# Will this change to a Trainium2 kernel pass its check?

The kernel runs 3 model parts in a row (aimv2, helium, llama1b) on the 8 cores of one Trainium2 chip. It is written with Tile and Bass and kept as a source tree under src/, which a build step joins into one file. The check builds it, runs it in the instruction-level simulator with the race detector on, and compares the outputs with a reference. The source before the change passes.

## The change

~~~diff
--- a/src/helium/loads.py
+++ b/src/helium/loads.py
@@ -6,15 +6,15 @@
     loads = []
     for w, at, n, name in ((wq, 0, HEADS * P, "q"), (wkv, 0, P, "k"), (wkv, PAIR * P, P, "v")):
         src = k.ins[f"helium_w_{name}"][first : first + 1024, :].rearrange("(p m u) c -> p m (u c)", p=P, u=PAIR)
-        loads.append((w, w[:, :, at : at + PAIR * n], src))
+        loads.append([(w, w[:, :, at + i : at + i + P], src[:, :, i : i + P]) for i in range(0, PAIR * n, P)])
     return loads
 def angles(k, b):
     return [(raw, raw[:], k.ins[name][:, :].rearrange("(p t) c -> p t c", p=P)) for raw, name in ((b.cosn, "helium_cos"), (b.sinn, "helium_sin"))]
 def load_front(k, b, after):
     low, high = rows(k, b, 0), rows(k, b, 1)
-    k.stream.load("load_helium", [*angles(k, b), low[0], high[0], *low[1:]], after=after)
+    k.stream.load("load_helium", [*angles(k, b), *low[0], *high[0], *low[1], *low[2]], after=after)
 def load_rest(k, b, after):
-    k.stream.load("load_helium_r", rows(k, b, 1)[1:], after=after)
+    k.stream.load("load_helium_r", sum(rows(k, b, 1)[1:], []), after=after)
 def load_back(k, b, after):
     src = k.ins["helium_w_o"][:, :].rearrange("(k p) c -> p k c", p=P)
     k.stream.load("load_helium_o", pieces(b.wo, b.wo[:], src, 8), after=after)
~~~

## Review

The diff splits the q, k and v weight loads of src/helium/loads.py into pieces of P columns. This search asks where the stream's load function, the pieces helper and the load names load_helium, load_helium_r and load_helium_o stand in src/.

~~~text
$ grep -rnE 'load_helium|def load\b|def pieces|load_front|load_rest|load_back|class .*Stream|\.stream\b' src
src/aimv2/loads.py:10:    k.stream.load("load_gains", [gains.load(k, "entry"), gains.load(k, "first")], queue="scalar")
src/aimv2/loads.py:11:    k.stream.load("load_entry", rows + weights)
src/aimv2/loads.py:18:    k.stream.load("load_mlp", [
src/schedule.py:78:        (project, a, 3), (send_x1, a, 3), (send_mix, a, 0), (h_loads.load_front, b, [a.x1s[3]]), gain(act, a.wu, range(2, 4)), (warm, 7, 1),
src/schedule.py:81:        (turn, a, 1), (down, a, 1, dve, act), (send_down, a, 1), (h_loads.load_rest, b, [a.dns[1]]),
src/schedule.py:97:        (sq, a, b, 0, act), (h_loads.load_back, b, [a.zR[0]]), (l_loads.load_queries, c, [a.zR[0]]),
src/schedule.py:105:        (h_project.run, a, b, 0), (l_loads.load_front, c, [b.mixb[0]]), (l_enter.send, b, c), (l_qkv.tables, c, 4),
src/schedule.py:111:        (l_loads.load_cache, c, "k", [0, 1], [c.xR, a.ys[3]]), (l_loads.load_cache, c, "v", [0, 1], [c.xR]), (l_loads.load_back, c, [c.xR]), (l_enter.turn, c), (l_enter.gain, c),
src/common/gains.py:20:def load(k, name):
src/common/core.py:4:from src.common.stream import Stream
src/common/core.py:12:        self.stream = Stream(tc)
src/common/stream.py:2:class Stream:
src/common/stream.py:7:    def load(self, name, loads, queue="sync", after=(), cap=None):
src/common/stream.py:19:def pieces(tensor, dst, src, step):
src/build.py:158:def load(name):
src/llama1b/loads.py:1:from src.common.stream import pieces
src/llama1b/loads.py:8:    k.stream.load("load_cache", [both[i] for i in halves], after=after)
src/llama1b/loads.py:12:    k.stream.load("load_llama1b", [(c.wq, c.wq[:], together(k.ins["llama1b_w_q"][:, :]))], after=after, cap=1024)
src/llama1b/loads.py:14:    k.stream.load("load_llama1b_a", [(c.angles, c.angles[:, i, :], k.ins[f"llama1b_{name}"][0:1, :]) for i, name in enumerate(("cos", "sin"))])
src/llama1b/loads.py:15:def load_front(k, c, after):
src/llama1b/loads.py:17:    k.stream.load("load_llama1b", loads, after=after, cap=512)
src/llama1b/loads.py:18:def load_back(k, c, after):
src/llama1b/loads.py:20:    k.stream.load("load_llama1b_o", pieces(c.wo, c.wo[:], src, 8), after=after)
src/helium/loads.py:1:from src.common.stream import pieces
src/helium/loads.py:13:def load_front(k, b, after):
src/helium/loads.py:15:    k.stream.load("load_helium", [*angles(k, b), low[0], high[0], *low[1:]], after=after)
src/helium/loads.py:16:def load_rest(k, b, after):
src/helium/loads.py:17:    k.stream.load("load_helium_r", rows(k, b, 1)[1:], after=after)
src/helium/loads.py:18:def load_back(k, b, after):
src/helium/loads.py:20:    k.stream.load("load_helium_o", pieces(b.wo, b.wo[:], src, 8), after=after)
~~~

The load function and pieces stand in src/common/stream.py at lines 7 and 19, and schedule.py calls load_front at line 78 and load_rest at line 81. This read asks how a load list becomes DMAs, semaphores and waits.

~~~text
$ cat -n src/common/stream.py | sed -n '1,40p'
1	RING = 12
2	class Stream:
3	    def __init__(self, tc):
4	        self.tc, self.nc = tc, tc.nc
5	        self.ring = [tc.alloc_semaphore(f"load{i}") for i in range(RING)]
6	        self.next = 0
7	    def load(self, name, loads, queue="sync", after=(), cap=None):
8	        done, count, engine = {}, {}, getattr(self.nc, queue)
9	        with self.tc.tile_critical(name=name, done=done):
10	            if after:
11	                engine.keepalive_nop([engine.lower_ap(t[:]) for t in after])
12	                done[self.ring[self.next % RING], 16] = [t[:] for t in after]
13	            for tensor, dst, src in loads:
14	                i = self.next % RING
15	                self.next += 1
16	                count[i] = count.get(i, 0) + 16
17	                engine.dma_start(dst, src, **({"max_dma_last_dim": cap} if cap else {})).then_inc(self.ring[i], 16)
18	                done.setdefault((self.ring[i], count[i]), []).append(tensor[:])
19	def pieces(tensor, dst, src, step):
20	    n = dst.shape[1]
21	    return [(tensor, dst[:, i : min(i + step, n)], src[:, i : min(i + step, n)]) for i in range(0, n, step)]
~~~

The same search placed the changed functions in src/helium/loads.py. This read asks what the source layout is, and whether the new column slices match the old ones.

~~~text
$ cat -n src/helium/loads.py | sed -n '1,21p'
1	from src.common.stream import pieces
2	from src.common.types import P
3	from src.helium.config import HEADS, PAIR
4	def rows(k, b, half):
5	    (wq, wkv), first = ((b.wq, b.wkv), 0) if half == 0 else ((b.tq, b.tkv), 1024)
6	    loads = []
7	    for w, at, n, name in ((wq, 0, HEADS * P, "q"), (wkv, 0, P, "k"), (wkv, PAIR * P, P, "v")):
8	        src = k.ins[f"helium_w_{name}"][first : first + 1024, :].rearrange("(p m u) c -> p m (u c)", p=P, u=PAIR)
9	        loads.append((w, w[:, :, at : at + PAIR * n], src))
10	    return loads
11	def angles(k, b):
12	    return [(raw, raw[:], k.ins[name][:, :].rearrange("(p t) c -> p t c", p=P)) for raw, name in ((b.cosn, "helium_cos"), (b.sinn, "helium_sin"))]
13	def load_front(k, b, after):
14	    low, high = rows(k, b, 0), rows(k, b, 1)
15	    k.stream.load("load_helium", [*angles(k, b), low[0], high[0], *low[1:]], after=after)
16	def load_rest(k, b, after):
17	    k.stream.load("load_helium_r", rows(k, b, 1)[1:], after=after)
18	def load_back(k, b, after):
19	    src = k.ins["helium_w_o"][:, :].rearrange("(k p) c -> p k c", p=P)
20	    k.stream.load("load_helium_o", pieces(b.wo, b.wo[:], src, 8), after=after)
~~~

The split slices start at at+i and i with width P, so they cover the former range if n is a multiple of P; stream.py line 16 adds 16 per load, and a load list longer than RING = 12 reuses a semaphore. This search asks for the values of HEADS, PAIR and P and for the declarations of the target tiles.

~~~text
$ grep -rnE '\bHEADS\b.*=|\bPAIR\b.*=|^P\b|\bwq\b|\bwkv\b|\btq\b|\btkv\b|cosn|sinn' src
src/aimv2/plan.py:24:HEADS = {
src/outputs.py:28:    early = a.mixR + a.x1R + a.dnR + a.zR + b.mixa + b.mixb + [c.xR, c.mixR, *c.kc, c.vc, c.wo, c.wq, c.wkv, b.wo]
src/common/types.py:8:P = 128
src/llama1b/mix.py:37:            inst = nc.tensor.matmul(mix[32 * q : 32 * q + HEADS, block(g)], weights, c.vc[:, b, t, :], start=False, stop=last)
src/llama1b/config.py:1:SEQS, WIDTH, HEAD, HEADS, PAST = 16, 2048, 64, 4, 512
src/llama1b/plan.py:10:FRONT_A = {"wq": ([P, KT, HEADS * HEAD], BF16)}
src/llama1b/plan.py:11:FRONT_B = {"wkv": ([P, 2, KT, HEAD], BF16)}
src/llama1b/loads.py:12:    k.stream.load("load_llama1b", [(c.wq, c.wq[:], together(k.ins["llama1b_w_q"][:, :]))], after=after, cap=1024)
src/llama1b/loads.py:16:    loads = [(c.wkv, c.wkv[:, i, :, :], together(k.ins[f"llama1b_w_{name}"][:, :])) for i, name in enumerate("kv")]
src/llama1b/qkv.py:33:        for cols, weights in ((slice(0, q), lambda i: c.wq[:, i, :]), (slice(q, COLUMNS), lambda i: c.wkv[:, :, i, :])):
src/llama1b/qkv.py:39:    k.pe.over(c.xg, c.wq, c.wkv, bank)
src/helium/config.py:1:TOKENS, HEAD, HEADS = 384, 128, 2
src/helium/config.py:4:PAIR = 2
src/helium/plan.py:6:    "wq": ([P, KT // PAIR, PAIR * HEADS * P], BF16),
src/helium/plan.py:7:    "wkv": ([P, KT // PAIR, PAIR * 2 * P], BF16),
src/helium/plan.py:8:    "tq": ([P, KT // PAIR, PAIR * HEADS * P], BF16),
src/helium/plan.py:9:    "tkv": ([P, KT // PAIR, PAIR * 2 * P], BF16),
src/helium/plan.py:13:    "cosn": ([P, TILES, 64], BF16),
src/helium/plan.py:14:    "sinn": ([P, TILES, 64], BF16),
src/helium/attention.py:12:    nc.tensor.matmul(bank[:, 0:keys], b.qkT[:, h, t * P : keys], b.qkT[:, HEADS, 0:keys], start=True, stop=False)
src/helium/weights.py:6:    return b.wq[:, m, u * Q + h * P : u * Q + (h + 1) * P]
src/helium/weights.py:10:    return b.wkv[:, m, at : at + P]
src/helium/weights.py:12:    tensor = ((b.wq, b.wkv), (b.tq, b.tkv))[half][part]
src/helium/weights.py:26:    low, high = ((b.wq, b.tq), (b.wkv, b.tkv))[part]
src/helium/weights.py:31:            b.at["added", part, PAIR * m + u] = n
src/helium/weights.py:34:    for i, raw in enumerate((b.cosn, b.sinn)):
src/helium/weights.py:38:    k.pool.over(b.cosn, b.sinn, b.twice)
src/helium/loads.py:5:    (wq, wkv), first = ((b.wq, b.wkv), 0) if half == 0 else ((b.tq, b.tkv), 1024)
src/helium/loads.py:7:    for w, at, n, name in ((wq, 0, HEADS * P, "q"), (wkv, 0, P, "k"), (wkv, PAIR * P, P, "v")):
src/helium/loads.py:12:    return [(raw, raw[:], k.ins[name][:, :].rearrange("(p t) c -> p t c", p=P)) for raw, name in ((b.cosn, "helium_cos"), (b.sinn, "helium_sin"))]
src/helium/qkv.py:23:    k.pe.over(received, (b.wq, b.wkv)[part > 0], k.bank[RAW[t][part > 0]])
~~~

With HEADS = 2 and PAIR = 2 the q list of each half has 4 pieces, k 2, v 2, so load_front has 2 + 4 + 4 + 2 + 2 = 14 loads against RING = 12: two semaphores carry two DMAs of one critical. Hazards: semaphore race on a wait for 16, tile dependence on the counts, and wrong columns. A second load on the same semaphore could mix its increments with those of the first. This search asks what docs/ says on semaphore increments by DMA and on the order of DMAs of one queue.

~~~text
$ grep -rnE 'tile_critical|done=|semaphore race|FIFO|in order|out of order|increment' docs
(library or docs, not printed)
~~~

The docs search pointed to docs/SKILL.md line 168, which names a section on critical sections and DMA completion semaphores. Where in docs/ do pages cover critical sections, done and a wait met by other increments?

~~~text
$ grep -rnE 'tile_critical|[Ss]emaphore[ -][Rr]ace|SemaphoreRace|Critical sections|DMA completion' docs/trainium-docs/programming-models
(library or docs, not printed)
~~~

The docs search pointed to 02-tile.md lines 112 to 140. What do the sections on DMA completion and on done= require when one semaphore carries several DMAs?

~~~text
$ cat -n docs/trainium-docs/programming-models/02-tile.md | sed -n '110,182p'
(library or docs, not printed)
~~~

02-tile.md shows that values of done count from the section's entry and that this core's increments of a listed semaphore are held back while an earlier section's count on it is still open, but order inside a body is the kernel's duty. Where does docs/ say whether the increments of two DMAs on one semaphore are ordered, and how a queue spreads a DMA?

~~~text
$ grep -rnE '(same|one) semaphore|SemaphoreRace|same queue|in flight' docs
(library or docs, not printed)
~~~

The docs search pointed to 05-dma-engines.md line 152 on two DMAs sharing a semaphore. What does that passage say of a wait for the first DMA's count?

~~~text
$ cat -n docs/trainium-docs/engines/05-dma-engines.md | sed -n '140,160p'
(library or docs, not printed)
~~~

The doc passage says that with two DMAs in flight on one semaphore, a wait for the first DMA's count can pass before that DMA has fully landed. Loads 13 and 14 of load_front (the two v pieces) take the semaphores of loads 1 and 2 (cosn, sinn). The search for cosn pointed to src/helium/weights.py lines 34 and 38; who reads cosn, sinn, and the weights, and when?

~~~text
$ cat -n src/helium/weights.py | sed -n '1,45p'
1	from src.common.types import ACT, ALU, P
2	from src.helium.config import GAIN, HEADS, KT, PAIR, TILES
3	Q = HEADS * P
4	def queries(b, j, h):
5	    m, u = divmod(j, PAIR)
6	    return b.wq[:, m, u * Q + h * P : u * Q + (h + 1) * P]
7	def key_or_value(b, j, which):
8	    m, u = divmod(j, PAIR)
9	    at = (which * PAIR + u) * P
10	    return b.wkv[:, m, at : at + P]
11	def scale(k, b, lane, half, part, tiles):
12	    tensor = ((b.wq, b.wkv), (b.tq, b.tkv))[half][part]
13	    k.take(lane, "gains2")
14	    for i in tiles:
15	        m, u = divmod(i, PAIR)
16	        gain = GAIN + 2 * i + half
17	        g = k.consts.gains2[:, gain : gain + 1]
18	        w = tensor[:, m, :].rearrange("p (s u c) -> p s u c", s=2, u=PAIR)[:, :, u, :] if part else tensor[:, m, u * Q : (u + 1) * Q]
19	        if lane is k.act:
20	            n = lane.add(k.nc.scalar.activation(w, w, ACT.Copy, scale=g))
21	        else:
22	            n = lane.add(k.nc.vector.tensor_scalar(w, w, g, None, ALU.mult))
23	        b.at["scaled", half, part, i] = n
24	    lane.over(tensor)
25	def add_up(k, b, part):
26	    low, high = ((b.wq, b.tq), (b.wkv, b.tkv))[part]
27	    for m in range(KT // PAIR):
28	        k.dve.wait(*(b.at.get(("scaled", half, part, PAIR * m + u)) for half in range(2) for u in range(PAIR)))
29	        n = k.dve.add(k.nc.vector.tensor_tensor(low[:, m, :], low[:, m, :], high[:, m, :], ALU.add))
30	        for u in range(PAIR):
31	            b.at["added", part, PAIR * m + u] = n
32	    k.dve.over(low, high)
33	def twice(k, b):
34	    for i, raw in enumerate((b.cosn, b.sinn)):
35	        for s in range(2):
36	            n = k.pool.add(k.nc.gpsimd.tensor_copy(b.twice[:, i, :, :, s], raw[:]))
37	    b.at["twice"] = n
38	    k.pool.over(b.cosn, b.sinn, b.twice)
39	def angles(k, b, numbers):
40	    nc = k.nc
41	    k.pe.wait(b.at["twice"])
42	    for i, number in enumerate(numbers):
43	        bank = k.bank[number]
44	        k.take(k.pe, number)
45	        for t in range(TILES):
~~~

Pool reads cosn and sinn at weights.py line 36. The weight reads of src/helium/weights.py also depend on where they stand in src/schedule.py. This read asks in what order src/schedule.py traces load_front, load_rest and the readers of the angles.

~~~text
$ cat -n src/schedule.py | sed -n '55,114p'
55	        (turn, a, 3), (copy, a, 3, dve), (squares, a, 3), (warm, 7, 4), (a_norm.roots, a),
56	    ]
57	def aimv2(k, a, b, c):
58	    act, dve = k.act, k.dve
59	    scores, exponents, copy, mix, send_mix = a_att.scores, a_att.exponents, a_att.copy, a_att.mix, a_att.send
60	    divide, weights = a_att.divide, a_att.weights
61	    project, send_x1 = a_project.run, a_project.send
62	    gain = lambda lane, w, tiles: (a_up.gains, a, lane, w, tiles)
63	    scale = lambda lane, half, part, tiles: (h_weights.scale, b, lane, half, part, tiles)
64	    sq, up, sums, roots = a_up.squares, a_up.products, a_up.sums, a_up.roots
65	    halve, activate, multiply, turn, down, send_down = a_up.halve, a_up.activate, a_up.multiply, a_up.turn, a_down.run, a_down.send
66	    queries, keys, values = a_qkv.copy_queries, a_qkv.copy_keys, a_qkv.copy_values
67	    return [
68	        (a_qkv.gains_qk, a), (a_qkv.gains_v, a), (a_norm.diagonals, a), (a_qkv.products_qk, a),
69	        (a_qkv.products_v, a, range(6)), (queries, a, 1, 1), (keys, a), (queries, a, 2, 2),
70	        (scores, a, 1), (a_qkv.products_v, a, (6, 7)), (scores, a, 2), (scores, a, 3), (exponents, a, 1), (values, a),
71	        (queries, a, 0, 1), (scores, a, 0), (exponents, a, 2),
72	        (warm, 4, 2), (divide, a, 1), (weights, a, 1), (exponents, a, 3), (warm, 5, 2), (copy, a, 1, dve), (mix, a, 1), (send_mix, a, 1),
73	        (divide, a, 2), (weights, a, 2), (warm, 6, 1), (copy, a, 2, act), (exponents, a, 0), (mix, a, 2), (send_mix, a, 2),
74	        (divide, a, 3), (weights, a, 3), (warm, 5, 2), (copy, a, 3, dve), (mix, a, 3), (send_mix, a, 3),
75	        (divide, a, 0), gain(dve, a.wg, range(1)), (warm, 4, 1),
76	        (project, a, 1), (send_x1, a, 1), (weights, a, 0), (copy, a, 0, act), gain(dve, a.wg, range(1, 5)), (gains.turn, 4, 2), (mix, a, 0), (warm, 7, 3),
77	        (project, a, 2), (send_x1, a, 2), gain(dve, a.wg, range(5, 8)), gain(act, a.wu, range(2)),
78	        (project, a, 3), (send_x1, a, 3), (send_mix, a, 0), (h_loads.load_front, b, [a.x1s[3]]), gain(act, a.wu, range(2, 4)), (warm, 7, 1),
79	        (sq, a, 1, dve), gain(dve, a.wu, range(4, 8)),
80	        (up, a, 1, 0, range(4)), (sums, a, 1), (roots, a, 1), (up, a, 1, 0, range(4, 8)), (halve, a, 1), (activate, a, 1), (up, a, 1, 1), (multiply, a, 1), (warm, 7, 1),
81	        (turn, a, 1), (down, a, 1, dve, act), (send_down, a, 1), (h_loads.load_rest, b, [a.dns[1]]),
82	        (sq, a, 2, dve), (up, a, 2, 0), (h_weights.twice, b), (sums, a, 2), (roots, a, 2), scale(dve, 0, 0, range(4)), (halve, a, 2), (activate, a, 2),
83	        (up, a, 2, 1), (sq, a, 3, act), scale(dve, 0, 0, range(4, 8)), (multiply, a, 2), (h_weights.angles, b, (4, 5)), (warm, 2, 3), (turn, a, 2),
84	        scale(act, 1, 0, range(4)), (warm, 2, 4),
85	        (a_fold.run, a, 1), (a_fold.send, a, 1), scale(dve, 0, 1, range(8)), (project, a, 0), scale(act, 1, 0, range(4, 8)), (down, a, 2, act, act),
86	        (send_down, a, 2), (h_weights.add_up, b, 0), (up, a, 3, 0), (sums, a, 3), (roots, a, 3), scale(dve, 1, 1, range(8)),
87	        (h_weights.add_up, b, 1), (halve, a, 3), (activate, a, 3), (up, a, 3, 1), (send_x1, a, 0), (multiply, a, 3), (warm, 7, 1),
88	    ]
89	def helium(k, a, b, c):
90	    act, dve = k.act, k.dve
91	    scores, exponents, divide, weights, keys = h_att.scores, h_att.exponents, h_att.divide, h_att.weights, l_cache.steps(k, c)
92	    up, turn, down, send_down, fold, send_z = a_up.products, a_up.turn, a_down.run, a_down.send, a_fold.run, a_fold.send
93	    sq, products, sums, roots, rounded, spread = h_norm.squares, h_qkv.products, h_norm.sums, h_norm.roots, h_qkv.rounded, h_norm.spread
94	    swap, values, table, rotate = h_qkv.swap, h_qkv.values, h_norm.table, h_qkv.rotate
95	    mix = lambda t, h: [(h_att.mix, b, t, h), (h_att.send, b, t, h)]
96	    return [
97	        (sq, a, b, 0, act), (h_loads.load_back, b, [a.zR[0]]), (l_loads.load_queries, c, [a.zR[0]]),
98	        (products, a, b, 0, 0), (rounded, b, 0, 0), (sums, b, 0), (roots, b, 0), (products, a, b, 0, 1), (swap, b, 0, 0),
99	        (products, a, b, 0, 2), (rounded, b, 0, 1), (rotate, b, 0, 0), (swap, b, 0, 1), (values, b, 0), (spread, b, 0), (table, b, 0), (rotate, b, 0, 1),
100	        (warm, 4, 4),
101	        (scores, b, 0, 0), (scores, b, 0, 1), (exponents, b, 0, 0), (exponents, b, 0, 1), (warm, 5, 5),
102	        (divide, b, 0, 0), (divide, b, 0, 1), (weights, b, 0, 0, dve), (weights, b, 0, 1, act), (warm, 5, 1), *mix(0, 0), *mix(0, 1), (fold, a, 2), (send_z, a, 2), (turn, a, 3),
103	        (down, a, 3, dve, act), (a_up.squares, a, 0, act), (up, a, 0, 0), (a_up.sums, a, 0), (a_up.roots, a, 0), (a_up.halve, a, 0), (a_up.activate, a, 0),
104	        (send_down, a, 3),
105	        (h_project.run, a, b, 0), (l_loads.load_front, c, [b.mixb[0]]), (l_enter.send, b, c), (l_qkv.tables, c, 4),
106	        (sq, a, b, 1, dve), (products, a, b, 1, 0), (rounded, b, 1, 0), (sums, b, 1), (roots, b, 1),
107	        (products, a, b, 1, 1), (swap, b, 1, 0), (products, a, b, 1, 2), (rounded, b, 1, 1), (rotate, b, 1, 0), (swap, b, 1, 1), (values, b, 1),
108	        (spread, b, 1), (table, b, 1), (rotate, b, 1, 1), (fold, a, 3), (send_z, a, 3),
109	        (scores, b, 1, 0), (scores, b, 1, 1), (warm, 2, 3),
110	        (exponents, b, 1, 0), (exponents, b, 1, 1),
111	        (l_loads.load_cache, c, "k", [0, 1], [c.xR, a.ys[3]]), (l_loads.load_cache, c, "v", [0, 1], [c.xR]), (l_loads.load_back, c, [c.xR]), (l_enter.turn, c), (l_enter.gain, c),
112	        (l_qkv.products, c, 0), (l_enter.sums, c), (divide, b, 1, 0), (divide, b, 1, 1), (l_enter.roots, c), (l_qkv.scale_tables, c), (l_qkv.products, c, 1),
113	        (l_qkv.rotate, c), (weights, b, 1, 0, act), (weights, b, 1, 1, act),
114	        (sq, a, b, 2, dve), (products, a, b, 2, 0), (rounded, b, 2, 0), *mix(1, 0), *mix(1, 1), keys[0], (products, a, b, 2, 1), (sums, b, 2), (roots, b, 2),
~~~

Pool's read of cosn and sinn is traced by schedule.py line 82, after load_front at line 78. Does any code of src/ itself wait on the load semaphores?

~~~text
$ grep -rnE 'tile_critical|wait_ge|RING|\.ring\b|\"twice\"|def over|def wait' src
src/common/core.py:21:    def wait_for(self, lane, *names):
src/common/stream.py:1:RING = 12
src/common/stream.py:5:        self.ring = [tc.alloc_semaphore(f"load{i}") for i in range(RING)]
src/common/stream.py:9:        with self.tc.tile_critical(name=name, done=done):
src/common/stream.py:12:                done[self.ring[self.next % RING], 16] = [t[:] for t in after]
src/common/stream.py:14:                i = self.next % RING
src/common/stream.py:17:                engine.dma_start(dst, src, **({"max_dma_last_dim": cap} if cap else {})).then_inc(self.ring[i], 16)
src/common/stream.py:18:                done.setdefault((self.ring[i], count[i]), []).append(tensor[:])
src/common/lanes.py:24:    def wait(self, *marks):
src/common/lanes.py:30:            self.engine.wait_ge(m.lane.sem, m.n)
src/common/lanes.py:31:    def over(self, *tensors):
src/common/lanes.py:50:        with self.tc.tile_critical(name=name, done=done):
src/helium/plan.py:15:    "twice": ([P, 2, TILES, 64, 2], BF16),
src/helium/weights.py:37:    b.at["twice"] = n
src/helium/weights.py:41:    k.pe.wait(b.at["twice"])
~~~

No src/ line waits on the load semaphores itself, so twice runs on Pool behind a wait that Tile adds from done. The detector's own rule stays open. Does the check report the mixed increments?

## Verdict

1. The change splits the q, k and v weight loads into P-column pieces. With HEADS = 2 and PAIR = 2 (helium/config.py), q has 4 pieces, k 2 and v 2. The slices at+i and i cover the old ranges (loads.py lines 7 to 9), so wrong columns are closed.
2. load_front held 2 + 1 + 1 + 2 = 6 DMAs. It now holds 2 + 4 + 4 + 2 + 2 = 14. load_rest goes from 2 to 4.
3. stream.py takes a semaphore per DMA from RING = 12 (lines 1, 14 to 18). Before, each DMA of load_helium had its own. Now DMAs 13 and 14 (the two v pieces) reuse those of DMAs 1 and 2 (cosn and sinn), in one tile_critical body.
4. Across sections, Tile holds this core's increments of a listed semaphore back while an earlier section's count on it is still open, so the shift of self.next is covered. Tile adds no waits between the instructions of a body, and stream.py has none between DMAs 1 and 13.
5. done gives cosn, sinn and the after tile a.x1s[3] the value 16, and wkv the value 32. Pool reads cosn and sinn (weights.py line 36), and Tile makes it wait for 16. Increments come from up to 16 DMA engines separately, so those of DMA 13 can fill the 16 before DMA 1 has landed.
6. This risk weighs most: a semaphore race. Open: the detector's own rule, and ring order may, less likely, excuse the reuse.

Forecast: semaphore race.

## The check

~~~text
tile_stack_aimv2_helium_llama1b.py: 45 modules, 1744 lines
E   concourse.bass_interp.WorkerRaceCondition: Worker process crashed during simulation: 1 (exit code 1), 2 (exit code 1), 3 (exit code 1), 4 (exit code 1), 5 (exit code 1), 6 (exit code 1), 7 (exit code 1), 8 (exit code 1)
E   Worker 1 raised bass_rust.SemaphoreRace: SP (I-937) increments semaphore 114:load9 from 32 to 48 and is not ordered after Pool (I-5636)'s wait for it >= 32, which can be met by SP (I-925) (incremented it to 32) and also by this update: on hardware the wait may pass after either.
E   (The other workers' errors are in this exception's `raised`, and on stderr.)
1 failed
~~~

## Finding the cause

The message names load9: Pool (I-5636) waits for it >= 32, SP (I-925) lifts it to 32 and SP (I-937), twelve instructions later, to 48. Does check.log show which semaphores the other workers name?

~~~text
$ grep -rnE 'SemaphoreRace|RaceCondition|I-925|I-937|I-5636|out of semaphores|[0-9]:load[0-9]+' check.log
29:bass_rust.SemaphoreRace: Pool (I-5636) waits for semaphore $114 load9 >= 32, which can be met by SP (I-925) (incremented it to 32) and also by SP (I-937) (incremented it to 48): on hardware the wait may pass after either.
43:bass_rust.SemaphoreRace: SP (I-937) increments semaphore 114:load9 from 32 to 48 and is not ordered after Pool (I-5636)'s wait for it >= 32, which can be met by SP (I-925) (incremented it to 32) and also by this update: on hardware the wait may pass after either.
57:bass_rust.SemaphoreRace: SP (I-937) increments semaphore 114:load9 from 32 to 48 and is not ordered after Pool (I-5636)'s wait for it >= 32, which can be met by SP (I-925) (incremented it to 32) and also by this update: on hardware the wait may pass after either.
71:bass_rust.SemaphoreRace: SP (I-937) increments semaphore 114:load9 from 32 to 48 and is not ordered after Pool (I-5636)'s wait for it >= 32, which can be met by SP (I-925) (incremented it to 32) and also by this update: on hardware the wait may pass after either.
85:bass_rust.SemaphoreRace: SP (I-937) increments semaphore 114:load9 from 32 to 48 and is not ordered after Pool (I-5636)'s wait for it >= 32, which can be met by SP (I-925) (incremented it to 32) and also by this update: on hardware the wait may pass after either.
99:bass_rust.SemaphoreRace: SP (I-937) increments semaphore 114:load9 from 32 to 48 and is not ordered after Pool (I-5636)'s wait for it >= 32, which can be met by SP (I-925) (incremented it to 32) and also by this update: on hardware the wait may pass after either.
113:bass_rust.SemaphoreRace: SP (I-937) increments semaphore 114:load9 from 32 to 48 and is not ordered after Pool (I-5636)'s wait for it >= 32, which can be met by SP (I-925) (incremented it to 32) and also by this update: on hardware the wait may pass after either.
127:bass_rust.SemaphoreRace: SP (I-937) increments semaphore 114:load9 from 32 to 48 and is not ordered after Pool (I-5636)'s wait for it >= 32, which can be met by SP (I-925) (incremented it to 32) and also by this update: on hardware the wait may pass after either.
141:E   concourse.bass_interp.WorkerRaceCondition: Worker process crashed during simulation: 1 (exit code 1), 2 (exit code 1), 3 (exit code 1), 4 (exit code 1), 5 (exit code 1), 6 (exit code 1), 7 (exit code 1), 8 (exit code 1)
142:E   Worker 1 raised bass_rust.SemaphoreRace: SP (I-937) increments semaphore 114:load9 from 32 to 48 and is not ordered after Pool (I-5636)'s wait for it >= 32, which can be met by SP (I-925) (incremented it to 32) and also by this update: on hardware the wait may pass after either.
~~~

The ring is sized at src/common/stream.py line 1, and load9 has number 114. In which other places does src/ allocate semaphores?

~~~text
$ grep -rnE 'alloc_semaphore|sems=|load_angles|load_tables|load_queries|load_entry|load_mlp|loads\.' src
src/aimv2/loads.py:4:def load_entry(k, p):
src/aimv2/loads.py:11:    k.stream.load("load_entry", rows + weights)
src/aimv2/loads.py:16:def load_mlp(k, p):
src/aimv2/loads.py:18:    k.stream.load("load_mlp", [
src/schedule.py:48:        (a_loads.load_entry, a),
src/schedule.py:51:        (a_loads.load_mlp, a), (a_loads.load_own, a), (h_project.load_own, b), (l_loads.load_angles, c),
src/schedule.py:78:        (project, a, 3), (send_x1, a, 3), (send_mix, a, 0), (h_loads.load_front, b, [a.x1s[3]]), gain(act, a.wu, range(2, 4)), (warm, 7, 1),
src/schedule.py:81:        (turn, a, 1), (down, a, 1, dve, act), (send_down, a, 1), (h_loads.load_rest, b, [a.dns[1]]),
src/schedule.py:97:        (sq, a, b, 0, act), (h_loads.load_back, b, [a.zR[0]]), (l_loads.load_queries, c, [a.zR[0]]),
src/schedule.py:105:        (h_project.run, a, b, 0), (l_loads.load_front, c, [b.mixb[0]]), (l_enter.send, b, c), (l_qkv.tables, c, 4),
src/schedule.py:111:        (l_loads.load_cache, c, "k", [0, 1], [c.xR, a.ys[3]]), (l_loads.load_cache, c, "v", [0, 1], [c.xR]), (l_loads.load_back, c, [c.xR]), (l_enter.turn, c), (l_enter.gain, c),
src/common/stream.py:5:        self.ring = [tc.alloc_semaphore(f"load{i}") for i in range(RING)]
src/common/lanes.py:16:        self.engine, self.sem = engine, tc.alloc_semaphore(name)
src/common/exchange.py:29:    with tc.collective(replica_groups=EVERYONE, shared_outs=buffers, sems=count) as handle:
src/llama1b/loads.py:11:def load_queries(k, c, after):
src/llama1b/loads.py:13:def load_angles(k, c):
src/helium/loads.py:9:        loads.append([(w, w[:, :, at + i : at + i + P], src[:, :, i : i + P]) for i in range(0, PAIR * n, P)])
~~~

check.log shows the same load9 race eight times: Pool's wait for 32 against SP's two increments. The src/ lines show no other allocation beyond lanes and the collective's sems. Does a ring of 14, one semaphore for each DMA of load_front, remove this race and pass the comparison?

The message names semaphore 114:load9: Pool (I-5636) waits for >= 32, SP (I-925) lifts it to 32 and SP (I-937) to 48, not ordered after that wait. Before load_front the stream issues 2 (load_gains), 10 (load_entry), 7 (load_mlp) and 2 (load_llama1b_a) DMAs, 21 in all, and 21 mod 12 = 9, so cosn takes load9. DMA 13 of the same section is 12 further and takes load9 again. load_helium grew from 6 to 14 DMAs through the per-P split in rows (helium/loads.py line 9), spread by load_front, past RING = 12 (stream.py line 1). Nothing in the body orders DMA 13 after Pool's wait for cosn (weights.py line 36), so early engine completions of DMA 13 could meet it.

~~~diff
--- a/src/common/stream.py
+++ b/src/common/stream.py
@@ -1,4 +1,4 @@
-RING = 12
+RING = 14
 class Stream:
     def __init__(self, tc):
         self.tc, self.nc = tc, tc.nc
~~~

With 14 semaphores the 14 DMAs of load_helium each have their own, and every other section has fewer. Tile orders reuse across sections. The SemaphoreRace on load9 should go away, and the kernel likely passes, provided two more semaphores fit.

~~~text
tile_stack_aimv2_helium_llama1b.py: 45 modules, 1744 lines
Relative error of output 0 in the simulator: 3.684e-03
Relative error of output 1 in the simulator: 6.046e-03
Relative error of output 2 in the simulator: 7.658e-03
1 passed
~~~

## Why

The split in rows of src/helium/loads.py raised the DMAs of section load_helium from 6 to 14, while Stream.load in src/common/stream.py took semaphores from a ring of 12. DMAs 13 and 14 therefore reused those of DMAs 1 and 2, cosn and sinn, inside one tile_critical body. The run reported SemaphoreRace on load9: Pool's wait for >= 32 could be met by SP (I-925) and also by SP (I-937), which was not ordered after that wait. With RING = 14 as the one edit, the check passed with the split kept. That edit also changes the semaphores of sections from load_mlp on.

Across these versions, the check failed where load_helium held more DMAs than the ring had semaphores, and passed where it held 6 against 12 or 14 against 14.

Read before the verdict: src/common/stream.py:1-40, src/helium/loads.py:1-21, docs/trainium-docs/programming-models/02-tile.md:110-182, docs/trainium-docs/engines/05-dma-engines.md:140-160, src/helium/weights.py:1-45, src/schedule.py:55-114.
